# Will this change to a Trainium2 kernel pass its check?

The kernel runs 3 model parts in a row (wan, longf, mobilellm) on the 8 cores of one Trainium2 chip. It is written with Tile and Bass and kept as a source tree under src/, which a build step joins into one file. The check builds it, runs it in the instruction-level simulator with the race detector on, and compares the outputs with a reference. The source before the change passes.

## The change

~~~diff
--- a/src/common/columns.py
+++ b/src/common/columns.py
@@ -1,34 +1,35 @@
 import concourse.bass as bass
+from src.common import loads
 from src.common.arena import Buf
 from src.common.kit import BF16, F32
 def buffers(name, first, turned, last):
     return [Buf(f"{name}.rows", 256, first, turned), Buf(f"{name}.cols", 512, turned, last)]
 def begin(kit, name, vectors, engine):
-    rows, at = kit.sb(f"{name}.rows", [128, 128], BF16), 0
+    rows, at, moves = kit.sb(f"{name}.rows", [128, 128], BF16), 0, []
     if any(kit.ins[source].shape[0] % 128 for _, source, _ in vectors):
         kit.nc.vector.memset(rows[:], 0.0)
     for _, source, n in vectors:
         vector, full = kit.ins[source], kit.ins[source].shape[0] // 128
-        engine.dma_start(out=rows[at:at + full, :], in_=vector[:128 * full].rearrange("(t p) -> t p", p=128))
+        moves.append((rows[at:at + full, :], vector[:128 * full].rearrange("(t p) -> t p", p=128)))
         if full < n:
-            engine.dma_start(out=rows[at + full:at + n, :vector.shape[0] - 128 * full], in_=vector[128 * full:].unsqueeze(0))
+            moves.append((rows[at + full:at + n, :vector.shape[0] - 128 * full], vector[128 * full:].unsqueeze(0)))
         at += n
+    loads.start(kit, engine, f"{name}.rows", rows, moves)
     kit.live[f"{name}.vectors"] = vectors
 def turn(kit, name):
-    nc, vectors, rows = kit.nc, kit.live[f"{name}.vectors"], kit.live[f"{name}.rows"]
-    cols, at = kit.sb(f"{name}.cols", [128, 128], F32), 0
+    vectors, at = kit.live[f"{name}.vectors"], 0
+    cols = kit.sb(f"{name}.cols", [128, 128], F32)
     for key, _, n in vectors:
         kit.col[key] = cols[:, at:at + n]
         at += n
-    ps = kit.ps("tr", [128, 128], BF16)
-    nc.tensor.transpose(ps[:, :at], rows[:at, :], kit.const["ident"][:at, :at])
-    nc.vector.tensor_copy(out=cols[:, :at], in_=ps[:, :at])
+    turn_rows(kit, kit.live[f"{name}.rows"], cols, at)
+def turn_rows(kit, rows, cols, count):
+    ps = kit.ps("tr", [128, count], BF16)
+    kit.nc.tensor.transpose(ps[:], rows[:count, :], kit.const["ident"][:count, :count])
+    kit.nc.vector.tensor_copy(out=cols[:, :count], in_=ps[:])
 def begin_pair(kit, name, sources, pairs, engine):
     rows, at = kit.sb(f"{name}_rows", [128, 128], BF16), bass.ds(kit.pid(engine) % pairs * 128, 128)
-    for i, source in enumerate(sources):
-        engine.dma_start(out=rows[i:i + 1, :], in_=kit.ins[source][at].unsqueeze(0))
+    loads.start(kit, engine, name, rows, [(rows[i:i + 1, :], kit.ins[s][at].unsqueeze(0)) for i, s in enumerate(sources)])
 def turn_pair(kit, name, count):
-    cols, ps = kit.sb(name, [128, count], F32), kit.ps("tr", [128, count], BF16)
-    kit.nc.tensor.transpose(ps[:], kit.live[f"{name}_rows"][:count, :], kit.const["ident"][:count, :count])
-    kit.nc.vector.tensor_copy(out=cols[:], in_=ps[:])
+    turn_rows(kit, kit.live[f"{name}_rows"], kit.sb(name, [128, count], F32), count)
 
--- /dev/null
+++ b/src/common/loads.py
@@ -0,0 +1,6 @@
+def start(kit, engine, name, tile, moves):
+    sem = kit.tc.alloc_semaphore(f"load_{name}".replace(".", "_"))
+    with kit.tc.tile_critical(name=f"load_{name}", done={(sem, 16 * len(moves)): [tile]}):
+        for out, source in moves:
+            engine.dma_start(out=out, in_=source).then_inc(sem, 16)
+
--- a/src/schedule.py
+++ b/src/schedule.py
@@ -31,7 +31,7 @@
 from src.mobilellm import qkv as mobile_qkv
 RING_BYTES, LANES = 8 * 12288, 4
 LIMIT = 200 * 1024
-STAGES = ["begin", "wan.mod", "wan.norm", "wan.qkv", "wan.ckv", "wan.attend", "wan.mix", "wan.out", "wan.cross", "wan.cout",
+STAGES = ["begin", "wan.mod", "wan.norm", "wan.qkv", "wan.attend", "wan.mix", "wan.out", "wan.cross", "wan.cout",
           "wan.ffn", "longf.qkv", "wan.emit", "longf.attend", "longf.out", "longf.ffn", "mobilellm.norm", "mobilellm.qkv",
           "longf.emit", "mobilellm.attend", "mobilellm.out", "mobilellm.ffn", "mobilellm.emit", "end"]
 def _open(tc, ins, outs):
@@ -83,9 +83,7 @@
     wan_norm_in.run(kit)
     _begin_later(kit)
     wan_qkv.run(kit)
-    wan_cross_kv.run(kit)
-    wan_mod.rest(kit)
-    wan_attend.run(kit)
+    wan_attend.run(kit, wan_cross_kv.steps(kit) + wan_mod.rest(kit))
     kit.tc.no_sync_barrier()
     wan_mod.rest_arrived(kit)
     wan_mix.own_rows(kit)
--- a/src/wan/attend.py
+++ b/src/wan/attend.py
@@ -1,40 +1,9 @@
 from src.common import softmax
-from src.common.kit import ACT, ALU, BF16, F32
+from src.common.kit import ACT, BF16
 from src.common.matmul import chain
-from src.common.norms import inverse_root
-from src.common.pipeline import by_hand, skewed
+from src.common.pipeline import skewed
 from src.wan import config as c
-def _roots(kit):
-    nc, ssqs = kit.nc, kit.live["wan.ssqs"]
-    total = kit.sb("wan.ssq_sum", [128, 3, 8], F32)
-    both, gap = total[:, 0:2], total[:, 2]
-    nc.vector.tensor_tensor(out=both, in0=ssqs[:, 0:2], in1=ssqs[:, 2:4], op=ALU.add)
-    for g in (4, 6):
-        nc.vector.tensor_tensor(out=both, in0=both, in1=ssqs[:, g:g + 2], op=ALU.add)
-    nc.vector.tensor_tensor(out=gap, in0=total[:, 1], in1=total[:, 0], op=ALU.subtract)
-    r, half = kit.sb("wan.rstds", [128, 3, 4], F32), kit.live["wan.half"][:, 0:1]
-    for i, col in ((0, 4), (2, 0)):
-        cols = slice(col, col + 4)
-        nc.vector.scalar_tensor_tensor(out=r[:, i], in0=gap[:, cols], scalar=half, in1=total[:, 0, cols], op0=ALU.mult, op1=ALU.add)
-    nc.vector.tensor_scalar(out=gap, in0=gap, scalar1=half, scalar2=-1.0, op0=ALU.mult, op1=ALU.mult)
-    nc.vector.tensor_tensor(out=r[:, 1], in0=gap[:, 4:8], in1=total[:, 1, 4:8], op=ALU.add)
-    inverse_root(kit, r[:], r[:], c.D, c.EPS)
-    nc.vector.tensor_single_scalar(out=r[:, 2], in_=r[:, 2], scalar=c.SCALE, op=ALU.mult)
-    return r
-def _scale_keys(kit, r):
-    nc, rows = kit.nc, []
-    with by_hand(kit):
-        for half in range(2):
-            rows.append(kit.ps("mix", [128, c.HALF]))
-            for t in range(c.HALF_TILES):
-                diag = kit.sb("wan.diag", [128, 128], F32, t)
-                nc.vector.tensor_scalar_mul(out=diag[:], in0=kit.const["ident32"][:], scalar1=r[:, half, t:t + 1])
-                nc.tensor.matmul(rows[half][:, 128 * t:128 * t + 128], lhsT=kit.const["ones32"][:], rhs=diag[:],
-                                 start=True, stop=True)
-        for ps, name in zip(rows, ("wan.kT", "wan.kT_far")):
-            kT = kit.live[name]
-            for j in range(c.HEADS_HERE):
-                nc.vector.tensor_tensor(out=kT[:, j], in0=kT[:, j], in1=ps[:], op=ALU.mult)
+from src.wan.qkv import query_scale
 class _Attention:
     def __init__(self, kit, r):
         self.kit, self.r, self.row, self.s, self.p, self.ps, self.pT = kit, r, {}, {}, {}, {}, {}
@@ -47,7 +16,7 @@
             kit.nc.tensor.matmul(s[:, c.HALF * half:c.HALF * half + c.HALF], lhsT=q, rhs=self.kT[half][:, j, :],
                                  start=True, stop=True)
         self.p[u] = kit.sb("wan.p", [128, c.ROWS], BF16, u)
-        self.row[u] = softmax.Rows(kit, "wan", s[:], self.p[u][:], 128, self.r[:, 2, t:t + 1], u)
+        self.row[u] = softmax.Rows(kit, "wan", s[:], self.p[u][:], 128, self.r[:, t:t + 1], u)
     def weights(self, u):
         self.row[u].shift()
         self.row[u].exponentials()
@@ -61,14 +30,17 @@
         softmax.evacuate(self.kit, u, self.pT[j][:, :, 128 * t:128 * t + 128], self.ps[u][:], 2)
     def mix(self, u):
         j, t = divmod(u, 4)
-        if t < 3:
+        parts = {3: slice(0, c.HALF)} if j < 2 else {2: slice(0, 384), 3: slice(384, c.HALF)}
+        if t not in parts:
             return
-        kit, ps = self.kit, self.kit.ps("mix", [128, c.HALF])
-        chain(kit.nc, ps[:], [(self.v[i // 4][:, i % 4, 128 * j:128 * j + 128], self.pT[j][:, i, :]) for i in range(8)])
-        kit.nc.scalar.activation(out=self.mixed[:, j, :], in_=ps[:], func=ACT.Identity, bias=kit.col["wan.b_v"][:, j:j + 1])
-def run(kit):
-    r = _roots(kit)
-    _scale_keys(kit, r)
-    a = _Attention(kit, r)
-    skewed(kit, 12, [(0, a.scores), (1, a.weights), (2, a.normalize), (3, a.evacuate), (4, a.mix)])
+        kit, at, n = self.kit, parts[t], parts[t].stop - parts[t].start
+        ps = kit.ps("mix", [128, n])
+        chain(kit.nc, ps[:], [(self.v[i // 4][:, i % 4, 128 * j:128 * j + 128], self.pT[j][:, i, at]) for i in range(8)])
+        kit.nc.scalar.activation(out=self.mixed[:, j, at], in_=ps[:], func=ACT.Identity, bias=kit.col["wan.b_v"][:, j:j + 1])
+def run(kit, gaps):
+    a = _Attention(kit, query_scale(kit))
+    def fill(u):
+        if u < len(gaps):
+            gaps[u]()
+    skewed(kit, 12, [(0, a.scores), (0, fill), (1, a.weights), (2, a.normalize), (3, a.evacuate), (4, a.mix)])
 
--- a/src/wan/cross_kv.py
+++ b/src/wan/cross_kv.py
@@ -1,3 +1,4 @@
+from src.common import loads
 from src.common.kit import ACT, ALU, BF16, F32
 from src.common.matmul import chain
 from src.common.norms import inverse_root
@@ -5,38 +6,48 @@
 from src.wan import config as c
 def begin(kit):
     mem = kit.sb("wan.mem", [128, c.D], BF16)
-    kit.nc.gpsimd.dma_start(out=mem[:], in_=kit.ins["wan_mem"])
-def run(kit):
-    nc, H = kit.nc, c.HEADS_HERE
-    mem, memT = kit.live["wan.mem"], kit.sb("wan.memT", [128, c.KT, 128], BF16)
-    for g in range(3):
-        ps = kit.ps("tr", [128, 4, 128], BF16)
+    loads.start(kit, kit.nc.gpsimd, "wan.mem", mem, [(mem[:], kit.ins["wan_mem"])])
+class _Own:
+    def __init__(self, kit):
+        self.kit, self.w, self.sq = kit, None, {}
+        self.memT = kit.sb("wan.memT", [128, c.KT, 128], BF16)
+        self.k, self.v = kit.sb("wan.ck_own", [128, c.HEADS_HERE, 128], BF16), kit.sb("wan.cv_own", [128, 384], BF16)
+        self.gain = kit.sb("wan.ck_gain", [128, c.HEADS_HERE], F32)
+    def turn(self, g):
+        kit, mem, ps = self.kit, self.kit.live["wan.mem"], self.kit.ps("gap", [128, 4, 128], BF16)
         for i in range(4):
             t = 4 * g + i
-            nc.tensor.transpose(ps[:, i, :], mem[:, 128 * t:128 * t + 128], kit.const["ident"][:])
-        nc.vector.tensor_copy(out=memT[:, 4 * g:4 * g + 4, :], in_=ps[:])
-    gain = kit.sb("wan.ck_gain", [128, H], F32)
-    nc.vector.tensor_tensor(out=gain[:], in0=kit.col["wan.g_ckn"], in1=kit.col["wan.g_cqn"], op=ALU.mult)
-    own, bias = kit.sb("wan.ck_own", [128, H, 128], BF16), kit.col["wan.b_ck"]
-    w, total = kit.stream.take("wan.ck"), kit.ps("st", [128, 128])
-    for j in range(H):
-        ps = kit.ps("mm", [128, 128])
-        chain(nc, ps[:], [(w[:, t, 128 * j:128 * j + 128], memT[:, t, :]) for t in range(c.KT)])
-        nc.vector.tensor_scalar(out=own[:, j, :], in0=ps[:], scalar1=bias[:, j:j + 1], scalar2=gain[:, j:j + 1],
+            kit.nc.tensor.transpose(ps[:, i, :], mem[:, 128 * t:128 * t + 128], kit.const["ident"][:])
+        kit.nc.vector.tensor_copy(out=self.memT[:, 4 * g:4 * g + 4, :], in_=ps[:])
+    def key(self, j):
+        kit, nc, bias = self.kit, self.kit.nc, self.kit.col["wan.b_ck"]
+        if j == 0:
+            self.w = kit.stream.take("wan.ck")
+            nc.gpsimd.tensor_tensor(out=self.gain[:], in0=kit.col["wan.g_ckn"], in1=kit.col["wan.g_cqn"], op=ALU.mult)
+        ps = kit.ps("gap", [128, 128])
+        chain(nc, ps[:], [(self.w[:, t, 128 * j:128 * j + 128], self.memT[:, t, :]) for t in range(c.KT)])
+        nc.vector.tensor_scalar(out=self.k[:, j, :], in0=ps[:], scalar1=bias[:, j:j + 1], scalar2=self.gain[:, j:j + 1],
                                 op0=ALU.add, op1=ALU.mult)
-        sq = kit.sb("wan.ck_sq", [128, 128], BF16, j)
-        nc.scalar.activation(out=sq[:], in_=ps[:], func=ACT.Square, bias=bias[:, j:j + 1])
-        nc.tensor.matmul(total[:], lhsT=kit.const["ones"][:], rhs=sq[:], start=j == 0, stop=j == H - 1)
-    ssq = kit.sb("wan.ck_ssq", [128, 128], F32)
-    nc.vector.tensor_copy(out=ssq[:], in_=total[:])
-    w, ps = kit.stream.take("wan.cv"), kit.ps("mm", [128, 384])
-    chain(nc, ps[:], [(memT[:, t, :], w[:, t, :]) for t in range(c.KT)])
-    own_v = kit.sb("wan.cv_own", [128, 384], BF16)
-    nc.vector.tensor_copy(out=own_v[:], in_=ps[:])
-    ck, cv, ssqs = kit.live["wan.ck"], kit.live["wan.cv"], kit.live["wan.ck_ssqs"]
-    kit.cross.gather("wan.ckv", [
-        (ck[:].rearrange("p r j c -> p r (j c)"), own[:].rearrange("p j c -> p (j c)")), (cv[:], own_v[:]),
-        (ssqs[:].rearrange("p g h c -> p (g h) c"), ssq[:])])
+        self.sq[j] = kit.sb("wan.ck_sq", [128, 128], BF16, j)
+        nc.scalar.activation(out=self.sq[j][:], in_=ps[:], func=ACT.Square, bias=bias[:, j:j + 1])
+    def value(self):
+        kit, nc = self.kit, self.kit.nc
+        w, ps = kit.stream.take("wan.cv"), kit.ps("gap", [128, 384])
+        chain(nc, ps[:], [(self.memT[:, t, :], w[:, t, :]) for t in range(c.KT)])
+        nc.vector.tensor_copy(out=self.v[:], in_=ps[:])
+    def send(self):
+        kit, nc, total = self.kit, self.kit.nc, self.kit.ps("gap", [128, 128])
+        chain(nc, total[:], [(kit.const["ones"][:], self.sq[j][:]) for j in range(c.HEADS_HERE)])
+        ssq = kit.sb("wan.ck_ssq", [128, 128], F32)
+        nc.vector.tensor_copy(out=ssq[:], in_=total[:])
+        ck, cv, ssqs = kit.live["wan.ck"], kit.live["wan.cv"], kit.live["wan.ck_ssqs"]
+        kit.cross.gather("wan.ckv", [
+            (ck[:].rearrange("p r j c -> p r (j c)"), self.k[:].rearrange("p j c -> p (j c)")), (cv[:], self.v[:]),
+            (ssqs[:].rearrange("p g h c -> p (g h) c"), ssq[:])])
+def steps(kit):
+    own = _Own(kit)
+    return [lambda: own.turn(0), lambda: own.turn(1), lambda: own.turn(2), lambda: own.key(0), lambda: own.key(1),
+            lambda: own.key(2), own.value, own.send]
 def scale(kit):
     nc, H, ck, ssqs = kit.nc, c.HEADS_HERE, kit.live["wan.ck"], kit.live["wan.ck_ssqs"]
     rstd = kit.sb("wan.ck_rstd", [128, 2, 128], F32)
--- a/src/wan/mod.py
+++ b/src/wan/mod.py
@@ -1,13 +1,12 @@
+from src.common import loads
 from src.common.kit import ACT, ALU, BF16, F32
 from src.common.matmul import chain
 from src.wan import config as c
 TILES = 6 * c.KT
 def begin(kit):
-    nc = kit.nc
-    cond = kit.sb("wan.cond", [c.KT, 128], BF16)
-    nc.scalar.dma_start(out=cond[:], in_=kit.ins["wan_cond"][0].rearrange("(t p) -> t p", p=128))
-    bias = kit.sb("wan.mod_bias_rows", [128, 128], BF16)
-    nc.scalar.dma_start(out=bias[:TILES, :], in_=kit.ins["wan_b_mod"].rearrange("(t p) -> t p", p=128))
+    for name, source, n in (("wan.cond", kit.ins["wan_cond"][0], c.KT), ("wan.mod_bias_rows", kit.ins["wan_b_mod"], TILES)):
+        rows = kit.sb(name, [n, 128], BF16)
+        loads.start(kit, kit.nc.scalar, name, rows, [(rows[:], source.rearrange("(t p) -> t p", p=128))])
 def _part(kit, key, turn, out):
     nc, cond = kit.nc, kit.live["wan.condT"]
     w, ps, own = kit.stream.take(f"wan.{key}"), kit.ps("st", [128, 3]), kit.sb("wan.mod_own", [128, 3], F32, turn)
@@ -33,8 +32,12 @@
     nc.vector.tensor_tensor(out=flat, in0=flat, in1=bias[:, :24], op=ALU.add)
     kit.col |= {"wan.shift1": flat[:, 0:12], "wan.gain1": flat[:, 12:24]}
 def rest(kit):
-    all_ = kit.live["wan.mod_rest"]
-    kit.cross.gather("wan.mod_rest", [_part(kit, f"mod_rest{i}", i + 1, all_[:, i]) for i in range(2)])
+    all_, pairs = kit.live["wan.mod_rest"], []
+    def step(i):
+        pairs.append(_part(kit, f"mod_rest{i}", i + 1, all_[:, i]))
+        if i == 1:
+            kit.cross.gather("wan.mod_rest", pairs)
+    return [lambda: step(0), lambda: step(1)]
 def rest_arrived(kit):
     flat = kit.live["wan.mod_rest"][:].rearrange("p a r f -> p (a r f)")
     kit.nc.vector.tensor_tensor(out=flat, in0=flat, in1=kit.live["wan.mod_bias"][:, 24:], op=ALU.add)
--- a/src/wan/norm_in.py
+++ b/src/wan/norm_in.py
@@ -1,4 +1,5 @@
 import concourse.bass as bass
+from src.common import loads
 from src.common.kit import ALU, BF16, F32
 from src.common.norms import affine, inverse_root
 from src.wan import config as c
@@ -8,11 +9,11 @@
     for t in range(c.HALF_TILES):
         x = kit.sb("wan.xrow", [128, c.D], BF16, t)
         kit.live[f"wan.xrow{t}"] = x
-        nc.sync.dma_start(out=x[:], in_=kit.ins["wan_x"][bass.ds(half * c.HALF + 128 * t, 128), :])
+        loads.start(kit, nc.sync, f"wan.x{t}", x, [(x[:], kit.ins["wan_x"][bass.ds(half * c.HALF + 128 * t, 128), :])])
     for i, name in enumerate(("cos", "sin")):
         rows = kit.sb("wan.trig_rows", [128, c.HALF_TILES, 64], BF16, i)
         kit.live[f"wan.{name}_rows"] = rows
-        nc.gpsimd.dma_start(out=rows[:], in_=kit.ins[f"wan_{name}"].rearrange("(t p) e -> p t e", p=128))
+        loads.start(kit, nc.gpsimd, f"wan.{name}", rows, [(rows[:], kit.ins[f"wan_{name}"].rearrange("(t p) e -> p t e", p=128))])
 def run(kit):
     nc, ident = kit.nc, kit.const["ident"]
     for i, name in enumerate(("cos", "sin")):
--- a/src/wan/plan.py
+++ b/src/wan/plan.py
@@ -6,13 +6,13 @@
 COLUMNS = [("b_q", 3), ("b_k", 3), ("g_qn", 3), ("g_kn", 3), ("b_v", 3), ("b_ck", 3), ("g_ckn", 3),
            ("g_cqn", 3), ("b_o", 12), ("b_cq", 12), ("b_co", 12), ("b_cv", 12), ("b_up", 18), ("b_down", 12)]
 BANKS = {"mm": (0, 1, 2), "tr": (3, 4), "st": (5,), "xt": (0, 1, 2, 3, 4, 5), "sc": (0, 1, 2, 3),
-         "tp": (4, 5), "mix": (6, 7), "acc": (2, 3, 4, 5, 6, 7), "up": (0, 1)}
+         "tp": (4, 5), "mix": (6,), "gap": (7,), "acc": (2, 3, 4, 5, 6, 7), "up": (0, 1)}
 def chunks():
     widths = [min(128, c.FF_HERE - at) for at in range(0, c.FF_HERE, 128)]
     return [widths[i:i + c.FF_CHUNK] for i in range(0, len(widths), c.FF_CHUNK)]
 def loads():
     out = [my_columns("wan.mod_in", "wan_w_mod", c.KT, 0, 384)]
-    out += [rows(f"wan.{n}", f"wan_w_{n}", 0, c.KT, 0, 384) for n in ("q", "k", "v", "ck", "cv")]
+    out += [rows(f"wan.{n}", f"wan_w_{n}", 0, c.KT, 0, 384) for n in ("k", "q", "v", "ck", "cv")]
     out += [my_columns(f"wan.mod_rest{i}", "wan_w_mod", c.KT, 3072 * (i + 1), 384) for i in range(2)]
     out += [rows(f"wan.{n}{i}", f"wan_w_{n}", 0, c.KT, 512 * i, 512) for n in ("o", "cq", "co") for i in range(3)]
     for i, widths in enumerate(chunks()):
@@ -23,9 +23,9 @@
 INBOX = [("wan.mod_in", [128, 8, 3], F32, "begin", "wan.norm"), ("wan.mod_rest", [128, 2, 8, 3], F32, "begin", "wan.emit"),
          ("wan.ck", [128, 8, 3, 128], BF16, "begin", "wan.cross"),
          ("wan.cv", [128, 8, 384], BF16, "begin", "wan.cross"), ("wan.ck_ssqs", [128, 4, 2, 128], F32, "begin", "wan.out"),
-         ("wan.ssqs", [128, 8, 8], F32, "begin", "wan.attend"), ("wan.kT_far", [128, 3, 512], BF16, "begin", "wan.attend"),
+         ("wan.ssqs_k", [128, 8, 4], F32, "begin", "wan.qkv"), ("wan.ssqs_q", [128, 8, 4], F32, "begin", "wan.attend"), ("wan.kT_far", [128, 3, 512], BF16, "begin", "wan.attend"),
          ("wan.v_far", [128, 4, 384], BF16, "begin", "wan.attend"), ("wan.mixes", [128, 8, 3, 64], BF16, "begin", "wan.out")]
-EXCHANGES = ["wan.mod_in", "wan.mod_rest", "wan.ckv", "wan.ssq", "wan.swap_k", "wan.swap_v", "wan.mix"]
+EXCHANGES = ["wan.mod_in", "wan.mod_rest", "wan.ckv", "wan.ssq_k", "wan.ssq_q", "wan.swap_k", "wan.swap_v", "wan.mix"]
 STAGE = [("wan.stage", [8, c.OWN, c.D])]
 INBOX_2 = [(f"wan.{n}_far", [128, c.KT, c.OWN], BF16, "wan.out", "wan.ffn") for n in ("h", "ff")]
 def buffers():
@@ -35,10 +35,10 @@
         Buf("wan.cond", 256, "begin", "wan.mod"), Buf("wan.condT", 32, "wan.mod", "wan.attend"),
         Buf("wan.mod_own", 12, "wan.mod", "wan.attend", 3),
         Buf("wan.mod_bias_rows", 256, "begin", "wan.mod"), Buf("wan.mod_bias", 288, "wan.mod", "wan.out"),
-        Buf("wan.mem", 3072, "wan.norm", "wan.ckv"), Buf("wan.memT", tile, "wan.ckv", "wan.ckv"),
-        Buf("wan.ck_own", 768, "wan.ckv", "wan.mix"), Buf("wan.cv_own", 768, "wan.ckv", "wan.mix"),
-        Buf("wan.ck_sq", 256, "wan.ckv", "wan.ckv", 3), Buf("wan.ck_ssq", 512, "wan.ckv", "wan.mix"),
-        Buf("wan.ck_gain", 12, "wan.ckv", "wan.ckv"),
+        Buf("wan.mem", 3072, "wan.norm", "wan.attend"), Buf("wan.memT", tile, "wan.attend", "wan.attend"),
+        Buf("wan.ck_own", 768, "wan.attend", "wan.mix"), Buf("wan.cv_own", 768, "wan.attend", "wan.mix"),
+        Buf("wan.ck_sq", 256, "wan.attend", "wan.attend", 3), Buf("wan.ck_ssq", 512, "wan.attend", "wan.mix"),
+        Buf("wan.ck_gain", 12, "wan.attend", "wan.attend"),
         Buf("wan.ck_rstd", 1024, "wan.mix", "wan.cross"),
         Buf("wan.xrow", 3072, "begin", "wan.norm", 4), Buf("wan.xhat", 3072, "wan.norm", "wan.norm", 2),
         Buf("wan.bn", 96, "wan.norm", "wan.norm", 4), Buf("wan.hT", 4 * tile, "wan.norm", "wan.qkv"),
@@ -47,9 +47,10 @@
         Buf("wan.pre", 1024, "wan.qkv", "wan.qkv", 3), Buf("wan.sq", 1024, "wan.qkv", "wan.qkv", 3),
         Buf("wan.rope.a", 2048, "wan.qkv", "wan.qkv", 2), Buf("wan.rope.b", 2048, "wan.qkv", "wan.qkv", 2),
         Buf("wan.qT", 3072, "wan.qkv", "wan.attend"), Buf("wan.kT", 3072, "wan.qkv", "wan.attend"),
-        Buf("wan.v", 3072, "wan.qkv", "wan.attend"), Buf("wan.ssq", 32, "wan.qkv", "wan.attend"), Buf("wan.half", 4, "begin", "wan.attend"),
-        Buf("wan.ssq_sum", 96, "wan.attend", "wan.attend"),
-        Buf("wan.rstds", 48, "wan.attend", "wan.attend"), Buf("wan.diag", 512, "wan.attend", "wan.attend", 2),
+        Buf("wan.v", 3072, "wan.qkv", "wan.attend"), Buf("wan.ssq_k", 16, "wan.qkv", "wan.attend"), Buf("wan.ssq_q", 16, "wan.qkv", "wan.attend"),
+        Buf("wan.half", 4, "begin", "wan.attend"),
+        Buf("wan.ssq_sum", 48, "wan.qkv", "wan.attend", 2),
+        Buf("wan.rstd_k", 16, "wan.qkv", "wan.qkv"), Buf("wan.rstd_q", 16, "wan.attend", "wan.attend"), Buf("wan.diag", 512, "wan.qkv", "wan.qkv", 2),
         Buf("wan.small", 16, "wan.attend", "wan.attend", 4), Buf("wan.p", 2048, "wan.attend", "wan.attend", 3),
         Buf("wan.pT", 8192, "wan.attend", "wan.attend", 2), Buf("wan.mix", 3072, "wan.attend", "wan.mix"),
         Buf("wan.xown", 3072, "wan.norm", "wan.mix"), Buf("wan.bias_o", 48, "wan.mix", "wan.out"),
--- a/src/wan/qkv.py
+++ b/src/wan/qkv.py
@@ -1,11 +1,12 @@
 from src.common import rope
 from src.common.kit import ACT, ALU, BF16, F32
 from src.common.matmul import chain
+from src.common.norms import inverse_root
 from src.common.pipeline import by_hand, skewed
 from src.wan import config as c
 class _Turned:
-    def __init__(self, kit, which, out, total, column):
-        self.kit, self.out, self.total, self.column = kit, out, total, column
+    def __init__(self, kit, which, out):
+        self.kit, self.which, self.out, self.total = kit, which, out, kit.ps("st", [128, c.HALF_TILES])
         self.w = kit.stream.take(f"wan.{which}")
         self.bias, self.gain = kit.col[f"wan.b_{which}"], kit.col[f"wan.g_{which}n"]
         self.ps, self.pre, self.sq, self.quarter = {}, {}, {}, {}
@@ -24,34 +25,59 @@
         self.quarter[j] = rope.turn(kit, "tr", self.pre[j][:], [128, c.HALF],
                                     kit.const["turn_pairs"][:].rearrange("p a b -> p (a b)"))
         for t in range(c.HALF_TILES):
-            at = self.column + t
-            kit.nc.tensor.matmul(self.total[:, at:at + 1], lhsT=self.sq[j][:, 128 * t:128 * t + 128],
-                                 rhs=kit.const["ones"][:, 0:1], start=j == 0 and at == 0,
+            kit.nc.tensor.matmul(self.total[:, t:t + 1], lhsT=self.sq[j][:, 128 * t:128 * t + 128],
+                                 rhs=kit.const["ones"][:, 0:1], start=j == 0 and t == 0,
                                  stop=j == c.HEADS_HERE - 1, skip_group_check=True)
     def combine(self, j):
         live = self.kit.live
         rope.combine(self.kit, "wan.rope", [(slice(0, 128), self.out[:, j, :])], self.pre[j][:], self.quarter[j][:], [128, c.HALF],
                      live["wan.cos"][:], live["wan.sin"][:], j)
-    def stages(self):
-        return [(0, self.product), (0, self.evacuate), (1, self.turn), (1, self.combine)]
+    def run(self):
+        kit = self.kit
+        skewed(kit, c.HEADS_HERE, [(0, self.product), (0, self.evacuate), (1, self.turn), (1, self.combine)])
+        ssq = kit.sb(f"wan.ssq_{self.which}", [128, c.HALF_TILES], F32)
+        kit.nc.vector.tensor_copy(out=ssq[:], in_=self.total[:])
+        kit.cross.gather(f"wan.ssq_{self.which}", [(kit.live[f"wan.ssqs_{self.which}"][:], ssq[:])])
 def _flat(tile):
     return tile[:].rearrange("p a b -> p (a b)")
+def _root(kit, which):
+    nc, ssqs = kit.nc, kit.live[f"wan.ssqs_{which}"]
+    total, r = kit.sb("wan.ssq_sum", [128, 3, 4], F32), kit.sb(f"wan.rstd_{which}", [128, 4], F32)
+    both, gap = total[:, 0:2], total[:, 2]
+    nc.vector.tensor_tensor(out=both, in0=ssqs[:, 0:2], in1=ssqs[:, 2:4], op=ALU.add)
+    for g in (4, 6):
+        nc.vector.tensor_tensor(out=both, in0=both, in1=ssqs[:, g:g + 2], op=ALU.add)
+    nc.vector.tensor_tensor(out=gap, in0=total[:, 1], in1=total[:, 0], op=ALU.subtract)
+    nc.vector.scalar_tensor_tensor(out=r[:], in0=gap, scalar=kit.live["wan.half"][:, 0:1], in1=total[:, 0],
+                                   op0=ALU.mult, op1=ALU.add)
+    inverse_root(kit, r[:], r[:], c.D, c.EPS)
+    return r
+def _scale_keys(kit, kT):
+    nc, r, ps = kit.nc, _root(kit, "k"), kit.ps("mm", [128, c.HALF])
+    for t in range(c.HALF_TILES):
+        diag = kit.sb("wan.diag", [128, 128], F32, t)
+        nc.vector.tensor_scalar_mul(out=diag[:], in0=kit.const["ident32"][:], scalar1=r[:, t:t + 1])
+        nc.tensor.matmul(ps[:, 128 * t:128 * t + 128], lhsT=kit.const["ones32"][:], rhs=diag[:], start=True, stop=True)
+    for j in range(c.HEADS_HERE):
+        nc.vector.tensor_tensor(out=kT[:, j], in0=kT[:, j], in1=ps[:], op=ALU.mult)
+def query_scale(kit):
+    r = _root(kit, "q")
+    kit.nc.vector.tensor_single_scalar(out=r[:], in_=r[:], scalar=c.SCALE, op=ALU.mult)
+    return r
 def run(kit):
     nc, live = kit.nc, kit.live
     qT, kT = kit.sb("wan.qT", [128, 3, c.HALF], BF16), kit.sb("wan.kT", [128, 3, c.HALF], BF16)
     v, hT = kit.sb("wan.v", [128, 4, 384], BF16), live["wan.hT"]
-    total = kit.ps("st", [128, 8])
-    skewed(kit, c.HEADS_HERE, _Turned(kit, "q", qT, total, 0).stages())
-    skewed(kit, c.HEADS_HERE, _Turned(kit, "k", kT, total, 4).stages())
-    ssq = kit.sb("wan.ssq", [128, 8], F32)
-    nc.vector.tensor_copy(out=ssq[:], in_=total[:])
-    kit.cross.gather("wan.ssq", [(live["wan.ssqs"][:], ssq[:])])
-    kit.cross.swap("wan.swap_k", [(_flat(live["wan.kT_far"]), _flat(kT))])
+    _Turned(kit, "k", kT).run()
+    _Turned(kit, "q", qT).run()
     w = kit.stream.take("wan.v")
     with by_hand(kit):
         for t in range(c.HALF_TILES):
             ps = kit.ps("mm", [128, 384])
             chain(nc, ps[:], [(hT[:, f, 128 * t:128 * t + 128], w[:, f, :]) for f in range(c.KT)])
             nc.scalar.copy(out=v[:, t, :], in_=ps[:])
+            if t == 0:
+                _scale_keys(kit, kT)
+    kit.cross.swap("wan.swap_k", [(_flat(live["wan.kT_far"]), _flat(kT))])
     kit.cross.swap("wan.swap_v", [(_flat(live["wan.v_far"]), _flat(v))])
 
~~~

## Review

The diff adds src/common/loads.py, which allocates one semaphore per load and a tile_critical with a done entry, and moves the cross_kv steps, on bank 7, and the mod.rest steps, still on ps "st", into the attention pipeline. Which lines of src/ already set up semaphores, criticals, pipeline order and by_hand sections?

~~~text
$ grep -rnE 'tile_critical|alloc_semaphore|by_hand|skewed|tile_set_cur_wait|priority|no_sync_barrier' src
src/wan/cross.py:5:from src.common.pipeline import by_hand, skewed
src/wan/cross.py:11:    with by_hand(kit):
src/wan/cross.py:54:    skewed(kit, c.KT, [(0, a.scores), (1, a.weights), (2, a.normalize), (3, a.evacuate), (4, a.mix)])
src/wan/attend.py:5:from src.common.pipeline import by_hand, skewed
src/wan/attend.py:26:    with by_hand(kit):
src/wan/attend.py:73:    skewed(kit, 12, [(0, a.scores), (1, a.weights), (2, a.normalize), (3, a.evacuate), (4, a.mix)])
src/wan/qkv.py:4:from src.common.pipeline import by_hand, skewed
src/wan/qkv.py:44:    skewed(kit, c.HEADS_HERE, _Turned(kit, "q", qT, total, 0).stages())
src/wan/qkv.py:45:    skewed(kit, c.HEADS_HERE, _Turned(kit, "k", kT, total, 4).stages())
src/wan/qkv.py:51:    with by_hand(kit):
src/mobilellm/attend.py:4:from src.common.pipeline import skewed
src/mobilellm/attend.py:36:    skewed(kit, c.KT, [(0, a.scores), (1, a.weights), (2, a.normalize), (3, a.evacuate), (4, a.mix)])
src/schedule.py:89:    kit.tc.no_sync_barrier()
src/schedule.py:107:    kit.tc.no_sync_barrier()
src/schedule.py:112:    kit.tc.no_sync_barrier()
src/schedule.py:118:    kit.tc.no_sync_barrier()
src/common/stream.py:42:        self.sems, self.lane = [kit.tc.alloc_semaphore(f"stream{i}") for i in range(lanes)], 0
src/common/stream.py:58:        with kit.tc.tile_critical(name=f"load_{load.key}", done=done):
src/common/ffn.py:5:from src.common.pipeline import by_hand
src/common/ffn.py:44:    with by_hand(kit):
src/common/pipeline.py:3:def by_hand(kit):
src/common/pipeline.py:5:def skewed(kit, n, stages):
src/common/pipeline.py:6:    with by_hand(kit):
src/longf/attend.py:4:from src.common.pipeline import skewed
src/longf/attend.py:58:    skewed(kit, 2 * c.TILES, [(0, a.scores), (1, a.weights), (2, a.normalize), (3, a.evacuate), (4, a.mix)])
src/longf/qkv.py:3:from src.common.pipeline import by_hand
src/longf/qkv.py:30:    with by_hand(kit):
~~~

The grep showed the alloc_semaphore call and the tile_critical of src/ at src/common/stream.py lines 42 and 58, and skewed and by_hand at src/common/pipeline.py lines 3 and 5. In the diff the take calls for wan.ck, wan.cv and the two mod_rest loads change place, and the load list is reordered to k, q, v. How does the stream match takes to loads, ring bytes and semaphore counts?

~~~text
$ cat -n src/common/stream.py | sed -n '1,75p'
1	from dataclasses import dataclass
2	from typing import Callable
3	import concourse.bass as bass
4	from concourse import mybir
5	from src.common.kit import BF16
6	SYNC = mybir.DependencyInfo(mybir.DependencyClass.Sync, mybir.DependencyReason.DATA)
7	PIECES = 4
8	@dataclass(frozen=True)
9	class Load:
10	    key: str
11	    shape: tuple
12	    parts: Callable
13	def rows(key, name, k0, kts, c0, cols, last=128):
14	    def parts(kit):
15	        w, full = kit.ins[name], kts - (last < 128)
16	        out, n = [], max(1, -(-full // PIECES))
17	        for t in range(0, full, n):
18	            k = min(n, full - t)
19	            source = w[(k0 + t) * 128:(k0 + t + k) * 128, c0:c0 + cols].rearrange("(t p) c -> p t c", p=128)
20	            out.append((slice(0, 128), slice(t, t + k), source))
21	        if last < 128:
22	            first = (k0 + full) * 128
23	            out.append((slice(0, last), full, w[first:first + last, c0:c0 + cols]))
24	        return out
25	    return Load(key, (128, kts, cols), parts)
26	def my_columns(key, name, kts, c0, cols):
27	    def parts(kit):
28	        at = bass.ds(kit.pid(kit.nc.sync) * cols + c0, cols)
29	        return [(slice(0, 128), slice(0, kts), kit.ins[name][:, at].rearrange("(t p) c -> p t c", p=128))]
30	    return Load(key, (128, kts, cols), parts)
31	def pair_columns(key, names, kts, pairs):
32	    def parts(kit):
33	        at = bass.ds(kit.pid(kit.nc.sync) % pairs * 128, 128)
34	        return [(slice(0, 128), i, kit.ins[n][:, at].rearrange("(t p) c -> p t c", p=128)) for i, n in enumerate(names)]
35	    return Load(key, (128, len(names), kts, 128), parts)
36	class Stream:
37	    def __init__(self, kit, loads, ring_bytes, lanes):
38	        self.kit, self.loads, self.ring_bytes = kit, loads, ring_bytes
39	        self.index = {load.key: i for i, load in enumerate(loads)}
40	        self.begun, self.next, self.last, self.paused, self.gate = 0, 0, None, False, None
41	        self.tiles, self.live, self.at = {}, {}, 0
42	        self.sems, self.lane = [kit.tc.alloc_semaphore(f"stream{i}") for i in range(lanes)], 0
43	    def has(self, key):
44	        return key in self.index
45	    def _place(self, i):
46	        size = 2
47	        for n in self.loads[i].shape[1:]:
48	            size *= n
49	        size = -(-size // 32) * 32
50	        at = self.at if self.at + size <= self.ring_bytes else 0
51	        if any(lo < at + size and at < hi for lo, hi in self.live.values()):
52	            return None
53	        return at, at + size
54	    def _start(self, i, lo, hi):
55	        load, kit, counts, nc = self.loads[i], self.kit, {}, self.kit.nc
56	        t = kit.arena.raw(f"w_{load.key}", load.shape, BF16, lo, hi - lo)
57	        done = {}
58	        with kit.tc.tile_critical(name=f"load_{load.key}", done=done):
59	            if self.gate is not None:
60	                after, self.gate = self.gate, None
61	                kit.tc.add_manual_dep(kit.tc.active_crit_inst, after, SYNC, reason="the stream's pause")
62	            for p, f, source in load.parts(kit):
63	                sem = self.sems[self.lane % len(self.sems)]
64	                self.lane += 1
65	                counts[sem] = counts.get(sem, 0) + 16
66	                nc.sync.dma_start(out=t[p, f], in_=source).then_inc(sem, 16)
67	            done.update({(sem, n): [t] for sem, n in counts.items()})
68	        self.tiles[i], self.live[i], self.at = t, (lo, hi), hi
69	    def run_ahead(self, most=None):
70	        end = len(self.loads) if most is None else self.index[most] + 1
71	        while self.begun < end and not self.paused and (place := self._place(self.begun)):
72	            self._start(self.begun, *place)
73	            self.begun += 1
74	    def pause(self):
75	        self.paused = True
~~~

Lines 45 to 67 of src/common/stream.py showed that each load gets a place in the ring and that its done counts are registered with a critical, as the new loads.start also registers a done count with one; the order rule of take lies after line 75. Does take demand the list order, and what releases a ring slot when wan.ck, wan.cv and mod_rest are taken within wan.attend?

~~~text
$ cat -n src/common/stream.py | sed -n '74,125p'
74	    def pause(self):
75	        self.paused = True
76	    def resume(self, after):
77	        self.paused, self.gate = False, after.ins.name
78	        self.run_ahead()
79	    def take(self, key, keep=False):
80	        i = self.index[key]
81	        assert i == self.next, (key, self.loads[self.next].key)
82	        if self.last is not None:
83	            self.free(self.last)
84	        self.run_ahead()
85	        assert i in self.tiles, f"{key} is needed while the stream pauses"
86	        self.next, self.last = i + 1, None if keep else key
87	        return self.tiles.pop(i)
88	    def free(self, key):
89	        self.live.pop(self.index[key])
90	        self.run_ahead()
~~~

The grep located skewed and by_hand at src/common/pipeline.py lines 3 to 6, and the diff adds a second stage of delay 0 named fill to the attention pipeline. In what program order do the stages of one step run, and does by_hand fix the order in which Tile issues them?

~~~text
$ cat -n src/common/pipeline.py | sed -n '1,30p'
1	from concourse import mybir
2	COMPUTE = frozenset({mybir.EngineType.PE, mybir.EngineType.Activation, mybir.EngineType.DVE})
3	def by_hand(kit):
4	    return kit.tc.manual_schedule(engines=set(COMPUTE))
5	def skewed(kit, n, stages):
6	    with by_hand(kit):
7	        for step in range(n + max(delay for delay, _ in stages)):
8	            for delay, stage in stages:
9	                if 0 <= step - delay < n:
10	                    stage(step - delay)
~~~

Line 81 of stream.py demands list order; the diff takes k, q, v, ck, cv, mod_rest0 and mod_rest1 in that order, and line 83 frees the previous tile. Lines 6 to 10 of pipeline.py run the stages in list order each step, so fill(s) precedes evacuate(s-3). The diff's mod step keeps ps "st" on bank 5, which "tp" also uses. How does the arena imported in columns.py place tiles and banks?

~~~text
$ cat -n src/common/arena.py | sed -n '1,80p'
1	from contextlib import ExitStack
2	from dataclasses import dataclass
3	import concourse.bass as bass
4	from src.common.kit import F32
5	BANK = 2048
6	GRAIN = 32
7	@dataclass(frozen=True)
8	class Buf:
9	    name: str
10	    bytes: int
11	    first: str
12	    last: str
13	    copies: int = 1
14	    @property
15	    def slot(self):
16	        return -(-self.bytes // GRAIN) * GRAIN
17	def place(stages, bufs, base):
18	    at = {name: i for i, name in enumerate(stages)}
19	    done, out = [], {}
20	    for b in sorted(bufs, key=lambda b: (at[b.first], -b.slot * b.copies)):
21	        lo, hi, size = at[b.first], at[b.last], b.slot * b.copies
22	        assert lo <= hi, b
23	        busy = sorted((o, o + n) for o, n, x, y in done if not (y < lo or hi < x))
24	        spot = base
25	        for start, end in busy:
26	            if spot + size <= start:
27	                break
28	            spot = max(spot, end)
29	        done.append((spot, size, lo, hi))
30	        out[b.name] = spot
31	    return out, max(o + n for o, n, _, _ in done)
32	class Arena:
33	    def __init__(self, tc, stages, bufs, banks, ring_bytes, limit):
34	        self.bufs = {b.name: b for b in bufs}
35	        assert len(self.bufs) == len(bufs), "two buffers of one name"
36	        self.at, top = place(stages, bufs, ring_bytes)
37	        assert top <= limit, f"the plan needs {top} bytes per partition, {limit} are there"
38	        self.top, self.banks, self.turns = top, banks, dict.fromkeys(banks, 0)
39	        self.stack = ExitStack()
40	        self.sbuf = self.stack.enter_context(tc.tile_pool(name="arena", bufs=1))
41	        self.psum = self.stack.enter_context(tc.tile_pool(name="banks", bufs=1, space=bass.MemoryType.PSUM))
42	        self.count = 0
43	    def close(self):
44	        self.stack.close()
45	    def _name(self, name):
46	        self.count += 1
47	        return f"{name.replace('.', '_')}_{self.count}"
48	    def sb(self, name, shape, dtype, turn=0):
49	        b = self.bufs[name]
50	        return self.raw(name, shape, dtype, self.at[name] + turn % b.copies * b.slot, b.bytes)
51	    def raw(self, name, shape, dtype, offset, room):
52	        size = (4 if dtype == F32 else 2)
53	        for n in shape[1:]:
54	            size *= n
55	        assert size <= room, f"{name}: {size} bytes do not fit into {room}"
56	        name = self._name(name)
57	        return self.sbuf.tile(list(shape), dtype, offset=offset, name=name, tag=name)
58	    def ps(self, group, shape, dtype=F32):
59	        size = (4 if dtype == F32 else 2)
60	        for n in shape[1:]:
61	            size *= n
62	        run = -(-size // BANK)
63	        ring = self.banks[group]
64	        turn = self.turns[group]
65	        if turn % len(ring) + run > len(ring):
66	            turn += len(ring) - turn % len(ring)
67	        first = ring[turn % len(ring)]
68	        self.turns[group] = turn + run
69	        name = self._name("ps_" + group)
70	        return self.psum.tile(list(shape), dtype, offset=first * BANK, name=name, tag=name)
~~~

The preceding lines showed how a tile reaches its bank, by turn and offset, and left open when it is released; the diff's attend.py shows the fill stage between scores and weights. Which banks and which tile tags do normalize and evacuate use in the attention class, and on what lines are the transposes issued?

~~~text
$ cat -n src/wan/attend.py | sed -n '36,75p'
36	            for j in range(c.HEADS_HERE):
37	                nc.vector.tensor_tensor(out=kT[:, j], in0=kT[:, j], in1=ps[:], op=ALU.mult)
38	class _Attention:
39	    def __init__(self, kit, r):
40	        self.kit, self.r, self.row, self.s, self.p, self.ps, self.pT = kit, r, {}, {}, {}, {}, {}
41	        self.mixed = kit.sb("wan.mix", [128, 3, c.HALF], BF16)
42	        self.kT, self.v = ([kit.live[n], kit.live[f"{n}_far"]] for n in ("wan.kT", "wan.v"))
43	    def scores(self, u):
44	        kit, (j, t) = self.kit, divmod(u, 4)
45	        s, q = kit.ps("sc", [128, c.ROWS]), kit.live["wan.qT"][:, j, 128 * t:128 * t + 128]
46	        for half in range(2):
47	            kit.nc.tensor.matmul(s[:, c.HALF * half:c.HALF * half + c.HALF], lhsT=q, rhs=self.kT[half][:, j, :],
48	                                 start=True, stop=True)
49	        self.p[u] = kit.sb("wan.p", [128, c.ROWS], BF16, u)
50	        self.row[u] = softmax.Rows(kit, "wan", s[:], self.p[u][:], 128, self.r[:, 2, t:t + 1], u)
51	    def weights(self, u):
52	        self.row[u].shift()
53	        self.row[u].exponentials()
54	    def normalize(self, u):
55	        self.row[u].normalize()
56	        self.ps[u] = softmax.turned(self.kit, "tp", self.p[u], 128, 8, 128)
57	    def evacuate(self, u):
58	        j, t = divmod(u, 4)
59	        if t == 0:
60	            self.pT[j] = self.kit.sb("wan.pT", [128, 8, c.HALF], BF16, j)
61	        softmax.evacuate(self.kit, u, self.pT[j][:, :, 128 * t:128 * t + 128], self.ps[u][:], 2)
62	    def mix(self, u):
63	        j, t = divmod(u, 4)
64	        if t < 3:
65	            return
66	        kit, ps = self.kit, self.kit.ps("mix", [128, c.HALF])
67	        chain(kit.nc, ps[:], [(self.v[i // 4][:, i % 4, 128 * j:128 * j + 128], self.pT[j][:, i, :]) for i in range(8)])
68	        kit.nc.scalar.activation(out=self.mixed[:, j, :], in_=ps[:], func=ACT.Identity, bias=kit.col["wan.b_v"][:, j:j + 1])
69	def run(kit):
70	    r = _roots(kit)
71	    _scale_keys(kit, r)
72	    a = _Attention(kit, r)
73	    skewed(kit, 12, [(0, a.scores), (1, a.weights), (2, a.normalize), (3, a.evacuate), (4, a.mix)])
~~~

The diff keeps ps "st" in _part of src/wan/mod.py, and its steps now run as fill(8) and fill(9). Which engines use that PSUM tile in _part, in what order, and what does the gather receive?

~~~text
$ cat -n src/wan/mod.py | sed -n '1,45p'
1	from src.common.kit import ACT, ALU, BF16, F32
2	from src.common.matmul import chain
3	from src.wan import config as c
4	TILES = 6 * c.KT
5	def begin(kit):
6	    nc = kit.nc
7	    cond = kit.sb("wan.cond", [c.KT, 128], BF16)
8	    nc.scalar.dma_start(out=cond[:], in_=kit.ins["wan_cond"][0].rearrange("(t p) -> t p", p=128))
9	    bias = kit.sb("wan.mod_bias_rows", [128, 128], BF16)
10	    nc.scalar.dma_start(out=bias[:TILES, :], in_=kit.ins["wan_b_mod"].rearrange("(t p) -> t p", p=128))
11	def _part(kit, key, turn, out):
12	    nc, cond = kit.nc, kit.live["wan.condT"]
13	    w, ps, own = kit.stream.take(f"wan.{key}"), kit.ps("st", [128, 3]), kit.sb("wan.mod_own", [128, 3], F32, turn)
14	    for j in range(3):
15	        chain(nc, ps[:, j:j + 1], [(w[:, t, 128 * j:128 * j + 128], cond[:, t:t + 1]) for t in range(c.KT)])
16	    nc.vector.tensor_copy(out=own[:], in_=ps[:])
17	    return out, own[:]
18	def first(kit):
19	    nc, ident = kit.nc, kit.const["ident"]
20	    ps = kit.ps("tr", [128, c.KT], BF16)
21	    nc.tensor.transpose(ps[:], kit.live["wan.cond"][:], ident[:c.KT, :c.KT])
22	    cond = kit.sb("wan.condT", [128, c.KT], BF16)
23	    kit.live["wan.silu"] = nc.scalar.activation(out=cond[:], in_=ps[:], func=ACT.Silu)
24	    ps, bias = kit.ps("tr", [128, TILES], BF16), kit.sb("wan.mod_bias", [128, TILES], F32)
25	    nc.tensor.transpose(ps[:], kit.live["wan.mod_bias_rows"][:TILES, :], ident[:TILES, :TILES])
26	    nc.vector.tensor_copy(out=bias[:], in_=ps[:])
27	    for i in (1, 4):
28	        at = bias[:, 12 * i:12 * i + 12]
29	        nc.vector.tensor_single_scalar(out=at, in_=at, scalar=1.0, op=ALU.add)
30	    all_ = kit.live["wan.mod_in"]
31	    kit.cross.gather("wan.mod_in", [_part(kit, "mod_in", 0, all_[:])])
32	    flat = all_[:].rearrange("p r f -> p (r f)")
33	    nc.vector.tensor_tensor(out=flat, in0=flat, in1=bias[:, :24], op=ALU.add)
34	    kit.col |= {"wan.shift1": flat[:, 0:12], "wan.gain1": flat[:, 12:24]}
35	def rest(kit):
36	    all_ = kit.live["wan.mod_rest"]
37	    kit.cross.gather("wan.mod_rest", [_part(kit, f"mod_rest{i}", i + 1, all_[:, i]) for i in range(2)])
38	def rest_arrived(kit):
39	    flat = kit.live["wan.mod_rest"][:].rearrange("p a r f -> p (a r f)")
40	    kit.nc.vector.tensor_tensor(out=flat, in0=flat, in1=kit.live["wan.mod_bias"][:, 24:], op=ALU.add)
41	    for i, name in enumerate(("gate1", "shift2", "gain2", "gate2")):
42	        kit.col[f"wan.{name}"] = flat[:, 12 * i:12 * i + 12]
~~~

_part takes ps "st" on line 13 of mod.py, PE writes it on line 15, and DVE copies it on line 16. BANKS puts "st" on bank 5 and "tp" on 4 and 5; arena.ps rotates by turn. If "tp" starts at turn 0, u=5 holds bank 5 at fill(8), before evacuate(5). What size is the turned tile, and which engines write and evacuate it in src/common/softmax.py?

~~~text
$ cat -n src/common/softmax.py | sed -n '1,55p'
1	from src.common.kit import ACT, ALU, AX, F32
2	class Rows:
3	    def __init__(self, kit, name, scores, out, rows, scale, turn):
4	        self.nc, self.scores, self.out = kit.nc, scores, out
5	        self.scale = scale
6	        t = kit.sb(f"{name}.small", [128, 4], F32, turn)
7	        self.top, self.bias, self.total = t[:rows, 0:1], t[:rows, 1:2], t[:rows, 2:3]
8	    def shift(self):
9	        axis = AX.X if len(self.scores.shape) == 2 else AX.XY
10	        if isinstance(self.scale, float) and self.scale == 1.0:
11	            return self.nc.vector.tensor_reduce(out=self.bias, in_=self.scores, axis=axis, op=ALU.max, negate=True)
12	        self.nc.vector.tensor_reduce(out=self.top, in_=self.scores, axis=axis, op=ALU.max)
13	        return self.nc.vector.tensor_scalar(out=self.bias, in0=self.top, scalar1=self.scale, scalar2=-1.0, op0=ALU.mult, op1=ALU.mult)
14	    def exponentials(self):
15	        self.nc.scalar.activation(out=self.out, in_=self.scores, func=ACT.Exp, bias=self.bias, scale=self.scale,
16	                                  accum_out=self.total)
17	    def normalize(self):
18	        self.nc.vector.reciprocal(out=self.total, in_=self.total)
19	        self.nc.vector.tensor_scalar_mul(out=self.out, in0=self.out, scalar1=self.total)
20	def evacuate(kit, turn, out, ps, period):
21	    if turn % period == period - 1:
22	        kit.nc.scalar.copy(out=out, in_=ps)
23	    else:
24	        kit.nc.vector.tensor_copy(out=out, in_=ps)
25	def turned(kit, group, p, rows, chunks, width):
26	    from_psum = kit.ps(group, [128, chunks, rows], p.dtype)
27	    for c in range(chunks):
28	        kit.nc.tensor.transpose(from_psum[:width, c, :], p[:rows, c * width:(c + 1) * width],
29	                                kit.const["ident"][:rows, :rows])
30	    return from_psum
~~~

The bank of tp number u depends on the turns counter that arena.py line 68 advances, and mix now has one bank. Which lines of src/ allocate from the groups tp, st, mix, gap, or turn tiles through softmax.turned, and where is an Arena built or a turns table reset?

~~~text
$ grep -rnE '"(tp|st|mix|gap)"|softmax\.turned|Arena\(|\.turns|\.banks|def turned' src
src/wan/cross_kv.py:21:    w, total = kit.stream.take("wan.ck"), kit.ps("st", [128, 128])
src/wan/cross.py:10:    total = kit.ps("st", [128, 1])
src/wan/cross.py:41:        self.ps[h] = softmax.turned(self.kit, "tp", self.p[h], 128, 2, 128)
src/wan/cross.py:48:            self.out[g] = kit.ps("mix", [128, 3, c.OWN])
src/wan/plan.py:8:BANKS = {"mm": (0, 1, 2), "tr": (3, 4), "st": (5,), "xt": (0, 1, 2, 3, 4, 5), "sc": (0, 1, 2, 3),
src/wan/plan.py:9:         "tp": (4, 5), "mix": (6, 7), "acc": (2, 3, 4, 5, 6, 7), "up": (0, 1)}
src/wan/mod.py:13:    w, ps, own = kit.stream.take(f"wan.{key}"), kit.ps("st", [128, 3]), kit.sb("wan.mod_own", [128, 3], F32, turn)
src/wan/attend.py:28:            rows.append(kit.ps("mix", [128, c.HALF]))
src/wan/attend.py:56:        self.ps[u] = softmax.turned(self.kit, "tp", self.p[u], 128, 8, 128)
src/wan/attend.py:66:        kit, ps = self.kit, self.kit.ps("mix", [128, c.HALF])
src/wan/qkv.py:43:    total = kit.ps("st", [128, 8])
src/mobilellm/attend.py:24:        self.ps[i] = softmax.turned(self.kit, "btp", self.p[i], 128, 4, 128)
src/schedule.py:43:    kit.arena = Arena(tc, STAGES, bufs, banks, RING_BYTES, LIMIT)
src/common/arena.py:38:        self.top, self.banks, self.turns = top, banks, dict.fromkeys(banks, 0)
src/common/arena.py:63:        ring = self.banks[group]
src/common/arena.py:64:        turn = self.turns[group]
src/common/arena.py:68:        self.turns[group] = turn + run
src/common/softmax.py:25:def turned(kit, group, p, rows, chunks, width):
src/common/norms.py:13:    ps = kit.ps("st", [128, n])
src/common/norms.py:47:    ps = kit.ps("st", [128, n])
src/longf/attend.py:37:        self.ps[u] = softmax.turned(self.kit, "ltp", self.p[u], 128, len(self.tiles(u // 2)), 128)
~~~

Line 70 of arena.py gives each PSUM tile an explicit offset in a pool with its own tag, and the overlap of "st" and "tp" on bank 5 then rests on Tile. Which lines of lib/concourse decide what a new tile waits for when a live older tile lies at the same offset, and what happens to later accesses of that older tile?

~~~text
$ grep -rnE 'overlap|release|offset=|deadlock|[Cc]ycle' lib/concourse/tile.py
(library or docs, not printed)
~~~

The src/ grep showed "tp" at attend.py line 56 and cross.py line 41, turns reset at arena.py line 38. softmax.py lines 21 to 24 put odd u's evacuation on ACT; 8 chunks of 128 BF16 fill bank 5 for u=5. The grep of lib/concourse/tile.py pointed to lines 78, 93 and 2735. What does the file say at lines 70 to 130 about a slot that cannot be freed?

~~~text
$ cat -n lib/concourse/tile.py | sed -n '70,130p'
(library or docs, not printed)
~~~

The previous lines left open whether Tile makes a tile at an occupied offset wait until the last access of the older tile, including accesses issued later in the program. Which lines of docs/ state this rule for pool tiles at explicit offsets and for manual_schedule order?

~~~text
$ grep -rnE 'last (use|access|read|reader)|explicit offset|offset=|manual_schedule|deadlock|stale' docs
(library or docs, not printed)
~~~

The docs grep showed, at docs/trainium-docs/programming-models/02-tile.md line 48, that overlapping placed tiles get a wait before the newer one's first write, the line being cut off there, and at line 184 that a manual region keeps written order per engine. Lines 70 to 130 of lib/concourse/tile.py did not settle the slot rule. Does the check on the changed kernel report the cycle on bank 5?

## Verdict

1. The change moves the wan.mod_rest parts into the attention pipeline as fill(8) and fill(9), after eight cross_kv steps. Before, schedule.py ran wan_mod.rest before wan_attend.run.
2. Those parts still take ps "st", bank 5 (mod.py:13). "tp" lies on banks 4 and 5 (plan.py:8-9). Its first user in schedule order is attend.py:56, from turn 0 (arena.py:38), one bank each (8*128*2 = 2048 bytes). So u=5 gets bank 5.
3. pipeline.py:7-10 runs fill(8) at step 8. normalize(5) filled bank 5 at step 7, and evacuate(5) comes later in step 8, as scalar.copy on ACT (softmax.py:21-22).
4. Tile makes the first write of an overlapping tile wait (02-tile.md:48); by_hand fixes PE, ACT and DVE order (pipeline.py:3-4, 02-tile.md:184). PE's mod matmul waits for ACT's evacuate(5); ACT has exponentials(7) ahead, which needs DVE's shift(7) (softmax.py:12-16); DVE has the copy at mod.py:16 ahead, which waits for that matmul. This is a cycle, and it weighs most.
5. The take order k, q, v, ck, cv, mod_rest0, mod_rest1 matches the new list (stream.py:81): closed.
6. Open: loads.start criticals, the gather semaphores, cross.py's use of the single "mix" bank, and SBUF room. They weigh less. That the wait covers the older tile's later read is likely.

Forecast: deadlock.

## The check

~~~text
tile_stack_wan_longf_mobilellm.py: 45 modules, 1695 lines
E   concourse.bass_interp.DeadlockException: Deadlock detected!
E   Tile w_wan_co0_194_1419 (needed by I-7759, InstRemoteWaitInc from src/common/stream.py:58) is waiting for a slot of tag 'w_wan_co0_194' (without tag= or offset=, a tile's tag is its name) of pool 'arena' (bufs=1); live tiles on the bytes of that tag's free slots: w_wan_mod_rest0_26_237.
E   Tile ps_st_188_1360 (needed by I-1362, InstMatmult from src/common/matmul.py:4) is waiting for a slot of tag 'ps_st_188' (without tag= or offset=, a tile's tag is its name) of pool 'banks' (bufs=1); live tiles on the bytes of that tag's free slots: ps_tp_181_1323.
E   If tiles on the same bytes must be live at the same time, give one of them other bytes, for example with offset= or a larger ring window.
Core 0 deadlocked waiting for tile slot w_wan_co0_194_1419 (space=SB, bytes=1572864, tag=Some("w_wan_co0_194_arena_95")) in I-7759
Core 0 deadlocked waiting for tile slot ps_st_188_1360 (space=PSUM, bytes=262144, tag=Some("ps_st_188_banks_98")) in I-1362
(cores stuck: [0]; every core's waits and its program are in check.log)
1 failed
~~~

## Finding the cause

The output answers the last question: the build deadlocks with ps_st_188 waiting for a slot whose bytes ps_tp_181 holds, and with w_wan_co0 waiting for w_wan_mod_rest0. Which lines of check.log show the waiting instructions of PE, DVE and ACT around I-1362?

~~~text
$ grep -rnE 'I-13(4[0-9]|5[0-9]|6[0-9]|7[0-9])\b|ps_st_188|ps_tp_181' check.log
2:Core 0, ins I-1363, InstMatmult from src/common/matmul.py:4 deadlocked waiting for instruction I-1362, InstMatmult from src/common/matmul.py:4 to start in instruction I-1363
3:Core 0, ins I-1364, InstMatmult from src/common/matmul.py:4 deadlocked waiting for instruction I-1363, InstMatmult from src/common/matmul.py:4 to start in instruction I-1364
4:Core 0, ins I-1365, InstMatmult from src/common/matmul.py:4 deadlocked waiting for instruction I-1364, InstMatmult from src/common/matmul.py:4 to start in instruction I-1365
5:Core 0, ins I-1366, InstMatmult from src/common/matmul.py:4 deadlocked waiting for instruction I-1365, InstMatmult from src/common/matmul.py:4 to start in instruction I-1366
6:Core 0, ins I-1367, InstMatmult from src/common/matmul.py:4 deadlocked waiting for instruction I-1366, InstMatmult from src/common/matmul.py:4 to start in instruction I-1367
7:Core 0, ins I-1368, InstMatmult from src/common/matmul.py:4 deadlocked waiting for instruction I-1367, InstMatmult from src/common/matmul.py:4 to start in instruction I-1368
8:Core 0, ins I-1369, InstMatmult from src/common/matmul.py:4 deadlocked waiting for instruction I-1368, InstMatmult from src/common/matmul.py:4 to start in instruction I-1369
9:Core 0, ins I-1370, InstMatmult from src/common/matmul.py:4 deadlocked waiting for instruction I-1369, InstMatmult from src/common/matmul.py:4 to start in instruction I-1370
10:Core 0, ins I-1371, InstMatmult from src/common/matmul.py:4 deadlocked waiting for instruction I-1370, InstMatmult from src/common/matmul.py:4 to start in instruction I-1371
11:Core 0, ins I-1372, InstMatmult from src/common/matmul.py:4 deadlocked waiting for instruction I-1371, InstMatmult from src/common/matmul.py:4 to start in instruction I-1372
12:Core 0, ins I-1373, InstMatmult from src/common/matmul.py:4 deadlocked waiting for instruction I-1372, InstMatmult from src/common/matmul.py:4 to start in instruction I-1373
13:Core 0, ins I-1374, InstMatmult from src/common/matmul.py:4 deadlocked waiting for instruction I-1373, InstMatmult from src/common/matmul.py:4 to start in instruction I-1374
14:Core 0, ins I-1375, InstMatmult from src/common/matmul.py:4 deadlocked waiting for instruction I-1373, InstMatmult from src/common/matmul.py:4 to start in instruction I-1375
15:Core 0, ins I-1375, InstMatmult from src/common/matmul.py:4 deadlocked waiting for instruction I-1374, InstMatmult from src/common/matmul.py:4 to start in instruction I-1375
16:Core 0, ins I-1376, InstMatmult from src/common/matmul.py:4 deadlocked waiting for instruction I-1375, InstMatmult from src/common/matmul.py:4 to start in instruction I-1376
17:Core 0, ins I-1376, InstMatmult from src/common/matmul.py:4 deadlocked waiting for instruction I-1373, InstMatmult from src/common/matmul.py:4 to start in instruction I-1376
[cut]
~~~

The src/ grep showed cross.py lines 41 and 48 taking "tp" and "mix", and the diff reduces "mix" to one bank. When is a mix tile of src/wan/cross.py evacuated relative to the allocation of the next one, and does bank 7 now have any user there?

~~~text
$ cat -n src/wan/cross.py | sed -n '1,60p'
1	from src.common import softmax
2	from src.common.kit import ACT, ALU, BF16, F32
3	from src.common.matmul import chain
4	from src.common.norms import inverse_root
5	from src.common.pipeline import by_hand, skewed
6	from src.wan import config as c
7	def _queries(kit):
8	    nc, xb, bias = kit.nc, kit.live["wan.xb"], kit.col["wan.b_cq"]
9	    qT, sq = kit.sb("wan.cqT", [128, c.KT, c.OWN], BF16), kit.sb("wan.cq_sq", [128, c.KT, c.OWN], BF16)
10	    total = kit.ps("st", [128, 1])
11	    with by_hand(kit):
12	        for g in range(3):
13	            w, ps = kit.stream.take(f"wan.cq{g}"), kit.ps("mm", [128, 4, c.OWN])
14	            for i in range(4):
15	                chain(nc, ps[:, i, :], [(w[:, t, 128 * i:128 * i + 128], xb[:, t, :]) for t in range(c.KT)])
16	            for i in range(4):
17	                h = 4 * g + i
18	                nc.vector.tensor_scalar_add(out=qT[:, h, :], in0=ps[:, i, :], scalar1=bias[:, h:h + 1])
19	                nc.scalar.activation(out=sq[:, h, :], in_=ps[:, i, :], func=ACT.Square, bias=bias[:, h:h + 1])
20	        chain(nc, total[:], [(sq[:, h, :], kit.const["ones"][:, 0:1]) for h in range(c.KT)])
21	        scale = kit.sb("wan.cq_rstd", [128, 1], F32)
22	        inverse_root(kit, scale[:], total[:], c.D, c.EPS)
23	        nc.vector.tensor_single_scalar(out=scale[:], in_=scale[:], scalar=c.SCALE, op=ALU.mult)
24	    return qT, scale
25	class _Attention:
26	    def __init__(self, kit):
27	        self.kit, self.row, self.p, self.ps, self.pT, self.out = kit, {}, {}, {}, {}, {}
28	        self.qT, self.scale = _queries(kit)
29	        self.mixed = kit.sb("wan.cmix", [128, c.KT, c.OWN], BF16)
30	    def scores(self, h):
31	        kit, (g, j) = self.kit, divmod(h, 3)
32	        s, ck = kit.ps("sc", [128, 2, 128]), kit.live["wan.ck"]
33	        kit.nc.tensor.matmul(s[:], lhsT=self.qT[:, h, :], rhs=ck[:, 2 * g:2 * g + 2, j, :], start=True, stop=True)
34	        self.p[h] = kit.sb("wan.cp", [128, 256], BF16, h)
35	        self.row[h] = softmax.Rows(kit, "wan.cs", s[:].rearrange("p a b -> p (a b)"), self.p[h][:], 128, self.scale[:, 0:1], h)
36	    def weights(self, h):
37	        self.row[h].shift()
38	        self.row[h].exponentials()
39	    def normalize(self, h):
40	        self.row[h].normalize()
41	        self.ps[h] = softmax.turned(self.kit, "tp", self.p[h], 128, 2, 128)
42	    def evacuate(self, h):
43	        self.pT[h] = self.kit.sb("wan.cpT", [128, 2, 128], BF16, h)
44	        softmax.evacuate(self.kit, h, self.pT[h][:], self.ps[h][:], 2)
45	    def mix(self, h):
46	        kit, (g, j), cv = self.kit, divmod(h, 3), self.kit.live["wan.cv"]
47	        if j == 0:
48	            self.out[g] = kit.ps("mix", [128, 3, c.OWN])
49	        out = self.out[g][:, j, :]
50	        chain(kit.nc, out, [(cv[:, 2 * g + i, 128 * j:128 * j + 128], self.pT[h][:, i, :]) for i in range(2)])
51	        kit.nc.scalar.activation(out=self.mixed[:, h, :], in_=out, func=ACT.Identity, bias=kit.col["wan.b_cv"][:, h:h + 1])
52	def run(kit):
53	    a = _Attention(kit)
54	    skewed(kit, c.KT, [(0, a.scores), (1, a.weights), (2, a.normalize), (3, a.evacuate), (4, a.mix)])
~~~

The message names ps_st_188, a tile of group "st", which plan.py puts on bank 5; bank 7 is the diff's "gap". Which lines of src/ define bank groups of all three models, and which of them reach bank 7?

~~~text
$ grep -rnE 'BANKS|"(mix|gap|acc|st|tp|bst|lst|btp|ltp|lmix|bmix)": \(' src
src/wan/plan.py:8:BANKS = {"mm": (0, 1, 2), "tr": (3, 4), "st": (5,), "xt": (0, 1, 2, 3, 4, 5), "sc": (0, 1, 2, 3),
src/wan/plan.py:9:         "tp": (4, 5), "mix": (6,), "gap": (7,), "acc": (2, 3, 4, 5, 6, 7), "up": (0, 1)}
src/mobilellm/plan.py:6:BANKS = {"bmm": (0, 1, 2), "bsc": (0, 1, 2, 3), "btp": (4, 5), "bmix": (6, 7), "bacc": (4, 5, 6, 7), "bup": (0, 1, 2, 3)}
src/schedule.py:42:    banks = wan_plan.BANKS | longf_plan.BANKS | mobile_plan.BANKS
src/longf/plan.py:7:BANKS = {"lmm": (0, 1, 2), "lqkv": (0, 1, 2, 3), "lsc": (0, 1), "ltp": (2, 3), "lmix": (4, 5, 6, 7), "lacc": (6, 7),
~~~

check.log showed the PE matmuls from I-1363 on waiting in written order behind I-1362. cross.py lines 47 to 51 fill and read one mix tile per three heads, and plan.py lines 8 and 9 give bank 7 to "gap" and "acc" of the wan groups. Does the build schedule the kernel once _part takes its PSUM tile from "gap", and do the eight cores then agree with the reference?

The message names ps_st_188, needed by matmul I-1362, waiting for the bytes of the live ps_tp_181. _part in src/wan/mod.py takes ps "st", bank 5, and "tp" of u=5 also lies on bank 5. The new line in src/schedule.py passes the eight cross_kv steps and then wan_mod.rest's steps as gaps to wan_attend.run, so the first part runs as fill(8). In step 8 that precedes evacuate(5), the reader that frees the bank. by_hand keeps written order: I-1362 on PE waits for the ACT copy of evacuate(5); ACT has exponentials(7) ahead, which needs shift(7) on DVE; DVE has the copy of own ahead, which needs I-1362's chain. The stream's w_wan_co0 waits for w_wan_mod_rest0, which the stuck matmuls read. The change gave its cross_kv steps "gap", bank 7, and left _part on "st".

~~~diff
--- a/src/wan/mod.py
+++ b/src/wan/mod.py
@@ -9,7 +9,7 @@
         loads.start(kit, kit.nc.scalar, name, rows, [(rows[:], source.rearrange("(t p) -> t p", p=128))])
 def _part(kit, key, turn, out):
     nc, cond = kit.nc, kit.live["wan.condT"]
-    w, ps, own = kit.stream.take(f"wan.{key}"), kit.ps("st", [128, 3]), kit.sb("wan.mod_own", [128, 3], F32, turn)
+    w, ps, own = kit.stream.take(f"wan.{key}"), kit.ps("gap", [128, 3]), kit.sb("wan.mod_own", [128, 3], F32, turn)
     for j in range(3):
         chain(nc, ps[:, j:j + 1], [(w[:, t, 128 * j:128 * j + 128], cond[:, t:t + 1]) for t in range(c.KT)])
     nc.vector.tensor_copy(out=own[:], in_=ps[:])
~~~

The build should find an order, since bank 7 is held within the attention steps by gap tiles that are read in the step that fills them. The run should then likely pass; the exchanges and the new load semaphores were not read to the end, so a second fault remains possible.

~~~text
tile_stack_wan_longf_mobilellm.py: 45 modules, 1695 lines
Relative error of output 0 in the simulator: 2.250e-03
Relative error of output 1 in the simulator: 4.442e-03
Relative error of output 2 in the simulator: 5.182e-03
1 passed
~~~

## Why

In src/wan/mod.py, _part took its PSUM tile from "st", bank 5, also a bank of "tp". The change placed the first mod_rest part as fill(8), written ahead of evacuate(5), while the tp tile of u=5 still awaited its copy. With PE, ACT and DVE in written order, the matmul waited for that copy, which stood on ACT behind exponentials(7), and so behind shift(7) and DVE's copy of the matmul's result. The build named ps_st_188 waiting on ps_tp_181; the ACT and DVE links come from the source. Changing only "st" to "gap", bank 7, in _part gave a pass.

In these runs, the first mod_rest tile failed when written between a same-bank tp tile's transposes and its copy, and held when written before the attention or placed on bank 7.

Read before the verdict: src/common/stream.py:1-75, src/common/stream.py:74-125, src/common/pipeline.py:1-30, src/common/arena.py:1-80, src/wan/attend.py:36-75, src/wan/mod.py:1-45, src/common/softmax.py:1-55, lib/concourse/tile.py:70-130.
